# Will this change to a Trainium2 kernel pass its check?

The kernel runs 3 model parts in a row (mamba780, stable3, mt5d) on the 8 cores of one Trainium2 chip. It is written with Tile and Bass and kept as a source tree under src/, which a build step joins into one file. The check builds it, runs it in the instruction-level simulator with the race detector on, and compares the outputs with a reference. The source before the change passes.

## The change

~~~diff
--- a/src/main.py
+++ b/src/main.py
@@ -25,7 +25,7 @@
         arena = Arena(nc, stack)
         g = Program(tc, arena, Consts(arena.rest), Vectors(arena.rest), Stream(tc))
         m, s = MambaPlan(arena), StablePlan(arena)
-        t = DecoderPlan(arena, s.spare)
+        t = DecoderPlan(arena, s.spare, s.gaps)
         inboxes = [m.every, m.y0, s.every, t.x, t.rests, t.every1, t.every2, t.every3, t.last]
         stack.enter_context(nc.allow_non_contiguous_dma(reason="vectors along the partitions"))
         stack.enter_context(tc.manual_schedule(engines=ORDERED))
--- a/src/mt5d/plan.py
+++ b/src/mt5d/plan.py
@@ -1,14 +1,16 @@
 from src.common.arena import BF16, F32
 from src.mt5d import config as c
 class Plan:
-    def __init__(self, r, spare):
+    def __init__(self, r, spare, gaps):
         def take(region, name, shape, dtype):
             setattr(self, name, region.take("t_" + name, shape, dtype))
+        for region, names in zip(gaps, (("wq", "wk"), ("wv", "wck", "wcv"), ("wcq",))):
+            for name in names:
+                take(region, name, [128, c.KT, c.OWN if name.endswith("v") else c.QK], BF16)
         keys, values = r.keys.again(), r.values.again()
         for name, shape in (
-            ("wq", [128, c.KT, c.QK]), ("wk", [128, c.KT, c.QK]), ("wv", [128, c.KT, c.OWN]), ("wo", [c.OWN, 8, c.D]),
-            ("mem", [128, c.MT, c.D]), ("wck", [128, c.KT, c.QK]), ("wcv", [128, c.KT, c.OWN]), ("wcq", [128, c.KT, c.QK]),
-            ("wco", [c.OWN, 8, c.D]), ("wg", [128, c.KT, c.HID]), ("wu", [128, c.KT, c.HID]), ("wd", [128, c.HT, c.D]),
+            ("mem", [128, c.MT, c.D]), ("wo", [c.OWN, 8, c.D]), ("wco", [c.OWN, 8, c.D]),
+            ("wg", [128, c.KT, c.HID]), ("wu", [128, c.KT, c.HID]), ("wd", [128, c.HT, c.D]),
             ("x", [c.T, 8, c.OWN]), ("every1", [c.OWN, 8 * c.T]), ("every2", [c.OWN, 8 * c.T]),
             ("every3", [c.T, 8, c.OWN]), ("last", [c.T, 8, c.OWN]), ("rests", [c.T, 8, 224]),
         ):
--- a/src/schedule.py
+++ b/src/schedule.py
@@ -2,7 +2,6 @@
 from concourse import mybir
 import concourse.bass as bass
 from src.common import consts
-from src.common.clock import warm
 from src.common.tables import EXP_TANH, LOG_EXP, switch
 from src.mamba780 import conv, decay, finish, gate, links, mix
 from src.mamba780 import load as m_load
@@ -19,72 +18,68 @@
 INT32 = mybir.dt.int32
 def by_core(columns):
     return columns.rearrange("t (r c) -> t r c", r=8)
-def mamba(g, m, s, at, x, ins, outs, turns):
+def mamba(g, m, s, t, at, x, ins, outs, turns):
     nc = g.nc
     with g.section("mamba in"):
         at.x = g.stream.vectors("m_x", nc.scalar, [(m.x, m.x[:], ins["mamba780_x"][:, :])])
         at.early = g.stream.vectors("m_early", nc.scalar, m_load.early(m, ins))
+        at.rows = g.stream.vectors("rows", nc.scalar, g.vectors.loads)
         at.pid = nc.sync.partition_id()
         at.late = g.stream.vectors("m_late", nc.sync, m_load.late(m, ins, at.pid))
         m_load.weights(g, m, ins, at, at.pid)
-        at.rows = g.stream.vectors("rows", nc.sync, g.vectors.loads)
+        s_load.cache(g, s.k[:3], ins["stable3_k_past"])
         g.stream.vectors("s_vectors", nc.sync, s_load.vectors(s, ins))
-        s_load.cache(g, s.k[:3], ins["stable3_k_past"])
         switch(g, LOG_EXP)
         at.ready = consts.build(g)
         at.cleared = links.clear(g, m)
         masks.masks(g, s, at)
-        nc.tensor.wait_ge(g.pool.sem, at.ready["ones32"])
-        warm(g, 5, 14)
         conv.diagonals(g, m, at, range(3, 5), at.early, 7)
         m_norm.norm(g, m, at)
         decay.steps(g, m, at)
         switch(g, EXP_TANH)
         conv.diagonals(g, m, at, range(0, 3), at.late, 6)
         at.pair = conv.conv(g, m, at, m.w_pair, at.w_pair, (3, 2), (4, 5))
+        decay.fade(g, m, at)
         at.vectors = g.vectors.turn(g, at.rows, 7)
-        decay.fade(g, m, at)
         gate.gate(g, m, at)
         links.links(g, m, at)
         conv.skips(g, m, at)
         at.val = conv.conv(g, m, at, m.w_val, at.w_val, (0, 3), (6, 7))
         links.weighted(g, m, at)
         mix.mix(g, m, at)
+        nc.sync.wait_ge(g.dve.sem, at.mg)
+        s_load.head_weights(g, s, ins, at.pid)
+        s_load.rest_weights(g, s, ins, at.pid)
         mix.parts(g, m, at)
         switch(g, LOG_EXP)
     x.deal(m.every[:].bitcast(INT32), m.mine[:].bitcast(INT32), "R p S c -> S p R c")
     with g.section("turn a"):
-        turns.turn("ADADAD", 0)
+        turns.turn("ADADADAD")
+        s_load.cache(g, s.k[:4], ins["stable3_k_past"], 3)
     with g.section("mamba out"):
         finish.finish(g, m, at)
         nc.sync.wait_ge(g.dve.sem, at.arrived)
-        s_load.cache(g, s.k[:4], ins["stable3_k_past"], 3)
+        for names, tiles in ((("w_q", "w_k", "w_v"), (t.wq, t.wk, t.wv)), (("w_ck", "w_cv", "w_cq"), (t.wck, t.wcv, t.wcq))):
+            t_load.heads(g, ins, at.pid, names, tiles)
+        s_load.cache(g, s.k, ins["stable3_k_past"], 4)
+        s_load.projections(g, s, ins)
     x.gather(m.y0[:], m.y[:], "R p c -> S p R c")
     nc.gpsimd.dma_start(out=by_core(outs[0][:, :]), in_=m.y0[:])
     with g.section("turn b"):
-        turns.turn("ADADAD", 2)
+        turns.turn("ADADADADAD")
 def stable(g, m, s, t, at, x, ins, outs, turns):
     nc = g.nc
     with g.section("attention"):
         own = s_load.residual(g, s, m.y0, nc.gpsimd.partition_id())
         s_norm.stats(g, s, at, m.y0)
-        nc.sync.wait_ge(g.dve.sem, at.arrived)
-        turns.tickets = dict(enumerate(s_load.cache(g, s.k, ins["stable3_k_past"], 4), 8))
-        weights = s_load.projections(g, s, ins)
-        turns.turn("DA", 2)
+        turns.turn("DA")
         s_norm.norm(g, s, at, m.y0)
-        turns.turn("ADADADAD", 2)
-        project.project(g, s, at, range(0, 1), weights)
-        turns.turn("DADA", 0)
-        project.project(g, s, at, range(1, 3), weights)
-        turns.turn("DADA", 0)
-        project.project(g, s, at, range(3, 5), weights)
-        v_loads = s_load.cache(g, s.v[:5], ins["stable3_v_past"])
+        turns.turn("ADADADADAD")
+        project.project(g, s, at, range(0, 5))
+        v_loads = s_load.cache(g, s.v[:4], ins["stable3_v_past"])
+        nc.sync.wait_ge(*own)
         nc.sync.wait_ge(g.pe.sem, at.h_read)
-        s_load.head_weights(g, s, ins, at.pid)
-        nc.sync.wait_ge(*own)
-        nc.sync.wait_ge(g.dve.sem, at.h)
-        v_loads += s_load.cache(g, s.v, ins["stable3_v_past"], 5)
+        v_loads += s_load.cache(g, s.v, ins["stable3_v_past"], 4)
         values.clear(g, s, at)
         project.turn(g, s, at, 0)
         queries.queries(g, s, at)
@@ -109,40 +104,37 @@
             values.values(g, s, at, v_loads, n)
         values.new_weights(g, s, at)
         values.finish(g, s, at)
-        nc.sync.wait_ge(g.pe.sem, at.scored)
+    x.gather(s.every[:, :32 * sc.B].rearrange("p (r h b) -> p r h b", r=8, h=sc.HEADS), s.mix[:], "R p h b -> S p R h b")
+    with g.section("head out"):
+        prepare.prepare(g, t)
+        out.out(g, s, s.y_head, s.x_head, s.wo_head, 2, slice(0, sc.HEAD_OUT))
+        nc.sync.wait_ge(g.pe.sem, g.pe.n)
         t_load.rows(g, ins, "mem", t.mem)
-        t_load.heads(g, ins, at.pid, ("w_ck", "w_cv"), (t.wck, t.wcv))
-        t_load.heads(g, ins, at.pid, ("w_q", "w_k", "w_v"), (t.wq, t.wk, t.wv))
-    x.gather(s.every[:, :32 * sc.B].rearrange("p (r h b) -> p r h b", r=8, h=sc.HEADS), s.mix[:], "R p h b -> S p R h b")
+    x.gather(t.x[:], s.y_head[:], "R p c -> S p R c")
+def decoder(g, s, t, at, x, ins, outs):
+    nc = g.nc
+    every1, every2 = (e[:].rearrange("p (r t) -> p r t", r=8) for e in (t.every1, t.every2))
     src = source.Source(g, t)
     with g.section("source"):
-        prepare.prepare(g, t)
         src.turn("ADADAD")
-    with g.section("head out"):
-        out.out(g, s, s.y_head, s.x_head, s.wo_head, 2, sc.HEAD_OUT)
-    x.gather(t.x[:], s.y_head[:], "R p c -> S p R c")
+    with g.section("own attention"):
+        t_norm.norm(g, t, at, t.x, 0)
+        nc.sync.wait_ge(g.pe.sem, g.pe.n)
+        t_load.out_weights(g, ins, "w_o", t.wo)
+        t_load.out_weights(g, ins, "w_co", t.wco)
+        own_attention.projections(g, t, at)
+        own_attention.scores(g, t, at)
+        out.out(g, s, s.y_rest, s.x_rest, s.wo_rest, 1, slice(0, sc.MID_OUT))
+        own_attention.mix(g, t, at)
+    x.gather(every1, t.mix[:], "R p t -> S p R t")
     with g.section("source keys"):
         for half in range(2):
             src.keys(half)
         src.values()
-def decoder(g, s, t, at, x, ins, outs):
-    nc = g.nc
-    every1, every2 = (e[:].rearrange("p (r t) -> p r t", r=8) for e in (t.every1, t.every2))
-    with g.section("own attention"):
-        t_norm.norm(g, t, at, t.x, 0)
-        nc.sync.wait_ge(g.pe.sem, g.pe.n)
-        s_load.rest_weights(g, s, ins, at.pid)
-        t_load.out_weights(g, ins, "w_o", t.wo)
-        t_load.heads(g, ins, at.pid, ("w_cq",), (t.wcq,))
-        own_attention.projections(g, t, at)
-        own_attention.scores(g, t, at)
-        own_attention.mix(g, t, at)
-    x.gather(every1, t.mix[:], "R p t -> S p R t")
     with g.section("cross attention"):
         halves = add_out.add_out(g, t, at, t.every1, t.wo, t.x, t.x1)
         t_norm.norm(g, t, at, t.x1, 1, halves)
         nc.sync.wait_ge(g.pe.sem, g.pe.n)
-        t_load.out_weights(g, ins, "w_co", t.wco)
         for name, tile in (("w_gate", t.wg), ("w_up", t.wu), ("w_down", t.wd)):
             t_load.rows(g, ins, name, tile)
         q = t_norm.project(g, t, at, t.wcq, 3)
@@ -153,7 +145,7 @@
         cross_attention.mix(g, t, at)
     x.gather(every2, t.cmix[:], "R p t -> S p R t")
     with g.section("rest out"):
-        out.out(g, s, s.y_rest, s.x_rest, s.wo_rest, 2, sc.REST_OUT)
+        out.out(g, s, s.y_rest, s.x_rest, s.wo_rest, 2, slice(sc.MID_OUT, sc.REST_OUT))
     x.gather(t.rests[:], s.y_rest[:], "R p c -> S p R c")
     with g.section("forward"):
         halves = add_out.add_out(g, t, at, t.every2, t.wco, t.x1, t.x2)
@@ -179,7 +171,7 @@
     m.g_o = g.vectors.add(ins["mamba780_g_o"])
     t.gains = [g.vectors.add(ins["mt5d_" + name]) for name in ("g_a", "g_c", "g_m")]
     turns = keys.Keys(g, s)
-    mamba(g, m, s, at, x, ins, outs, turns)
+    mamba(g, m, s, t, at, x, ins, outs, turns)
     stable(g, m, s, t, at, x, ins, outs, turns)
     decoder(g, s, t, at, x, ins, outs)
 
--- a/src/stable3/keys.py
+++ b/src/stable3/keys.py
@@ -4,7 +4,6 @@
 class Keys:
     def __init__(self, g, p):
         self.g, self.p, self.count, self.free, self.turned, self.open = g, p, 0, [None, None], {}, None
-        self.tickets = {}
     def turn(self, engines, warm_bank=None):
         g = self.g
         nc, pe, act, dve = g.nc, g.pe, g.act, g.dve
@@ -14,9 +13,6 @@
         for letter in engines:
             tile, at = self.p.k[self.count // c.TURNS], self.count % c.TURNS
             flat = tile[:, 1024 * at:1024 * at + 1024]
-            for load in {0: (2 * (self.count // c.TURNS),), 2: (2 * (self.count // c.TURNS) + 1,)}.get(at, ()):
-                if load in self.tickets:
-                    nc.tensor.wait_ge(*self.tickets[load])
             side = self.count % 2
             ps = g.arena.bank(6 + side, BF16)
             if self.free[side]:
--- a/src/stable3/out.py
+++ b/src/stable3/out.py
@@ -3,11 +3,11 @@
 Alu = mybir.AluOpType
 def out(g, p, y, x, weights, bank, cols):
     nc, pe, dve = g.nc, g.pe, g.dve
-    ps = g.arena.bank(bank)[:, :cols]
+    ps = g.arena.bank(bank)[:, :cols.stop - cols.start]
     for i in range(32):
-        last = nc.tensor.matmul(ps, p.every[:, c.B * i:c.B * i + 128], weights[:, i, :], start=i == 0, stop=i == 31)
+        last = nc.tensor.matmul(ps, p.every[:, c.B * i:c.B * i + 128], weights[:, i, cols], start=i == 0, stop=i == 31)
     done = pe.up(last)
     nc.vector.wait_ge(pe.sem, done)
-    dve.up(nc.vector.tensor_tensor(y[:], ps[:c.B], x[:], Alu.add))
+    dve.up(nc.vector.tensor_tensor(y[:, cols], ps[:c.B], x[:, cols], Alu.add))
     g.finished(p.every, weights, y, x, g.arena.pairs[bank // 2])
 
--- a/src/stable3/plan.py
+++ b/src/stable3/plan.py
@@ -11,7 +11,7 @@
         self.w = [third.take(f"s_w{i}", [128, 3, c.GROUP, c.OWN], BF16) for i in range(c.KT // c.GROUP)]
         take(first, "wo_head", [c.HEAD, 32, c.HEAD_OUT], BF16)
         take(first, "wo_rest", [c.HEAD, 32, c.REST_OUT], BF16)
-        take(r.first.again(), "h", [128, c.D], BF16)
+        take(r.values.again(49920), "h", [128, c.D], BF16)
         take(second, "every", [c.HEAD, 32 * c.B + 32], BF16)
         for name, shape, dtype in (
             ("gb", [128, 2, c.KT], BF16), ("gain", [128, 2, c.KT], F32), ("turn", [c.B, 2, 2 * c.ROT], BF16),
@@ -40,4 +40,5 @@
         ):
             take(work, name, shape, dtype)
         self.spare = work
+        self.gaps = [second, first, r.rest]
 
--- a/src/stable3/project.py
+++ b/src/stable3/project.py
@@ -1,15 +1,12 @@
 from concourse import mybir
 from src.stable3 import config as c
 Act, Alu, Axis = mybir.ActivationFunctionType, mybir.AluOpType, mybir.AxisListType
-def project(g, p, at, groups, tickets):
+def project(g, p, at, groups):
     nc, pe, act, dve = g.nc, g.pe, g.act, g.dve
     if 0 in groups:
         nc.tensor.wait_ge(dve.sem, at.ht_dve)
         nc.tensor.wait_ge(act.sem, at.ht_act)
     for kt in range(c.GROUP * groups.start, c.GROUP * groups.stop):
-        if kt % c.GROUP == 0:
-            for ticket in tickets[kt // c.GROUP]:
-                nc.tensor.wait_ge(*ticket)
         tile = p.w[kt // c.GROUP]
         for i in range(3):
             last = nc.tensor.matmul(g.arena.bank(2 + i)[:c.B, :c.OWN], p.ht[:, kt, :], tile[:, i, kt % c.GROUP, :],
~~~

## Review

The diff moves the tile h in src/stable3/plan.py to r.values.again(49920) and adds the list gaps = [second, first, r.rest], from which six decoder weights (wq, wk, wv, wck, wcv, wcq) are now taken. Which regions do first, second, third and work come from, and which tiles lie in each of them?

~~~text
$ cat -n src/stable3/plan.py | sed -n '1,45p'
1	from src.common.arena import BF16, F32
2	from src.stable3 import config as c
3	class Plan:
4	    def __init__(self, r):
5	        def take(region, name, shape, dtype):
6	            tensor = region.take("s_" + name, shape, dtype)
7	            setattr(self, name, tensor)
8	        keys, values, first, second, third = (x.again() for x in (r.keys, r.values, r.first, r.second, r.third))
9	        self.k = [keys.take(f"s_k{i}", [128, c.IN_TILE * c.ROW], BF16) for i in range(c.PAIRS // c.IN_TILE)]
10	        self.v = [values.take(f"s_v{i}", [128, c.IN_TILE * c.ROW], BF16) for i in range(c.PAIRS // c.IN_TILE)]
11	        self.w = [third.take(f"s_w{i}", [128, 3, c.GROUP, c.OWN], BF16) for i in range(c.KT // c.GROUP)]
12	        take(first, "wo_head", [c.HEAD, 32, c.HEAD_OUT], BF16)
13	        take(first, "wo_rest", [c.HEAD, 32, c.REST_OUT], BF16)
14	        take(r.first.again(), "h", [128, c.D], BF16)
15	        take(second, "every", [c.HEAD, 32 * c.B + 32], BF16)
16	        for name, shape, dtype in (
17	            ("gb", [128, 2, c.KT], BF16), ("gain", [128, 2, c.KT], F32), ("turn", [c.B, 2, 2 * c.ROT], BF16),
18	            ("sums", [128, 3], F32), ("weights", [128, 3], F32), ("mean", [128, 1], F32), ("sq", [128, 2], F32), ("var", [128, 1], F32),
19	            ("log", [128, 1], F32), ("rstd", [128, 1], F32),
20	            ("ht", [128, c.KT, c.B], BF16), ("qk", [c.B, 2, c.OWN], BF16), ("straight", [c.B, 2, c.HEADS, 2 * c.ROT], F32), ("swap", [c.B, 2, c.HEADS, 2, c.ROT], F32),
21	            ("v_new", [c.B, c.OWN], BF16), ("s_new", [c.B, c.HEADS], F32),
22	            ("qt", [c.HEAD, c.B, c.HEADS], BF16), ("shift", [c.HEAD, 320], BF16),
23	            ("new", [128, c.THIRDS], F32), ("top", [128, c.THIRDS], F32), ("shift_by", [128, c.THIRDS], F32), ("total", [128, c.THIRDS], F32),
24	            ("p_new", [128, c.THIRDS], F32), ("inverse", [128, c.THIRDS], F32),
25	            ("by_seq", [c.B, 2, 16], F32),
26	            ("third", [c.B, c.THIRDS], F32),
27	            ("by_pair", [128, 16, 2], F32),
28	            ("by_head", [128, 2, 2], F32),
29	            ("by_side", [128, 2], F32),
30	            ("x_head", [c.B, c.HEAD_OUT], BF16), ("x_rest", [c.B, c.REST_OUT], BF16),
31	        ):
32	            take(r.rest, name, shape, dtype)
33	        work = r.third.again()
34	        for name, shape, dtype in (
35	            ("product", [c.B, c.HEADS, c.HEAD], F32), ("s_spread", [c.B, 2, 2, 16, 2], F32), ("qb", [128, 12, c.PAIRS, 2 * c.HEADS], BF16),
36	            ("mask", [128, c.LOW, 2, 16], F32), ("st", [128, c.THIRDS, c.SPAN], F32), ("e", [128, c.THIRDS, c.SPAN], BF16), ("p", [128, c.THIRDS, c.SPAN], BF16),
37	            ("pb", [128, c.THIRDS, c.LOW, c.IN_THIRD, 2 * c.HEADS], BF16), ("p_spread", [128, c.THIRDS, 32], F32),
38	            ("new_diag", [c.B, c.HEADS, c.B], BF16), ("mix", [c.HEAD, c.HEADS, c.B], BF16),
39	            ("y_head", [c.B, c.HEAD_OUT], BF16), ("y_rest", [c.B, c.REST_OUT], BF16),
40	        ):
41	            take(work, name, shape, dtype)
42	        self.spare = work
~~~

The regions come from an arena r: keys, values, first, second and third are taken again, wo_head and wo_rest lie in first, every in second, small tiles in r.rest and work in third. The import names src/common/arena.py. What are the sizes of these regions, what does again(offset) do, and does take refuse an overflow?

~~~text
$ cat -n src/common/arena.py | sed -n '1,60p'
1	from concourse import mybir
2	from src.common import memory
3	BF16, F32 = mybir.dt.bfloat16, mybir.dt.float32
4	BYTES = {BF16: 2, F32: 4}
5	class Region:
6	    def __init__(self, arena, start, end):
7	        self.arena, self.start, self.end, self.at = arena, start, end, start
8	    def again(self, skip=0):
9	        return Region(self.arena, self.start + skip, self.end)
10	    def take(self, name, shape, dtype, owner=None):
11	        count = BYTES[dtype]
12	        for n in shape[1:]:
13	            count *= n
14	        at = (self.at + 31) // 32 * 32
15	        assert at + count <= self.end, f"{name}: {at + count - self.end} bytes too many"
16	        self.at = at + count
17	        tensor = self.arena.nc.alloc_sbuf_tensor_at(name, list(shape), dtype, offset=self.arena.base + at)
18	        if owner is not None:
19	            owner.append(tensor)
20	        return tensor
21	class Arena:
22	    def __init__(self, nc, stack):
23	        self.nc = nc
24	        slab = stack.enter_context(nc.sbuf_tensor("arena", [128, memory.SIZE], mybir.dt.uint8))
25	        self.base = nc.lookup_mloc(slab).addr
26	        for name, (start, end) in memory.SPANS.items():
27	            setattr(self, name, Region(self, start, end))
28	        self.pairs = [nc.alloc_psum_tensor(f"pair{i}", [128, 1024], F32) for i in range(4)]
29	    def bank(self, i, dtype=F32):
30	        span = self.pairs[i // 2][:, 512 * (i % 2):512 * (i % 2) + 512]
31	        return span if dtype is F32 else span.bitcast(dtype)
~~~

The same listing of src/stable3/plan.py leaves shapes in config names. Which numbers do the three config files give for KT, OWN, QK, D, GROUP, PAIRS, ROW, IN_TILE, HEAD_OUT, MID_OUT, REST_OUT and the others used in the plans, and is MID_OUT of the diff defined anywhere?

~~~text
$ grep -rnE '^[A-Z_0-9, ]+ = |^    def take|\.again\(' src
src/main.py:12:CORES = ("core_a", "core_b", "hbm")
src/stable3/config.py:1:B = 96
src/stable3/config.py:2:PAIRS = B // 2
src/stable3/config.py:3:D = 2560
src/stable3/config.py:4:INNER, REPEAT = 1536, 1024
src/stable3/config.py:5:KT = D // 128
src/stable3/config.py:6:GROUP = 4
src/stable3/config.py:7:HEADS = 4
src/stable3/config.py:8:HEAD = 80
src/stable3/config.py:9:ROT = 10
src/stable3/config.py:10:LOW = 8
src/stable3/config.py:11:ROW = HEAD * LOW
src/stable3/config.py:12:OWN = HEADS * HEAD
src/stable3/config.py:13:EPS = 1e-6
src/stable3/config.py:14:SCALE = 0.111803399
src/stable3/config.py:15:HEAD_OUT, MID_OUT, TAIL_OUT = 96, 96, 128
src/stable3/config.py:16:REST_OUT = MID_OUT + TAIL_OUT
src/stable3/config.py:17:THIRDS, IN_THIRD = 3, 16
src/stable3/config.py:18:SPAN = 32 * LOW
src/stable3/config.py:19:HIDE = -1e30
src/stable3/config.py:20:IN_TILE = 8
src/stable3/config.py:21:IN_LOAD = 4
src/stable3/config.py:22:TURNS = IN_TILE * ROW // 1024
src/stable3/config.py:23:CUTS = []
src/stable3/plan.py:8:        keys, values, first, second, third = (x.again() for x in (r.keys, r.values, r.first, r.second, r.third))
src/stable3/plan.py:14:        take(r.first.again(), "h", [128, c.D], BF16)
src/stable3/plan.py:33:        work = r.third.again()
src/mamba780/config.py:1:D = 1536
src/mamba780/config.py:2:KT = D // 128
src/mamba780/config.py:3:OWN = 3072 // 8
src/mamba780/config.py:4:INNER = 3072
src/mamba780/config.py:5:TILES = OWN // 128
src/mamba780/config.py:6:HEADS = 6
src/mamba780/config.py:7:TAPS = 4
src/mamba780/config.py:8:OUT = D // 8
src/mamba780/config.py:9:PART = OUT + 2
src/mamba780/config.py:10:EPS = 1e-5
src/mamba780/plan.py:6:        work = r.values.again()
src/mamba780/plan.py:10:        first, second = r.first.again(), r.second.again()
src/mamba780/plan.py:33:        inbox = r.values.again(55040)
(73 lines in all)
~~~

Line 15 of src/common/arena.py asserts on overflow, again(skip) restarts a region at its start plus skip, and src/stable3/config.py line 15 defines MID_OUT as 96. The region bounds come from memory.SPANS, not yet seen. Which tiles do the lines of src/mamba780/plan.py, found by the again() list, place in values, first, second and third?

~~~text
$ cat -n src/mamba780/plan.py | sed -n '1,50p'
1	from src.common.arena import BF16, F32
2	from src.mamba780 import config as c
3	class Plan:
4	    def __init__(self, r):
5	        self.tensors = []
6	        work = r.values.again()
7	        def take(region, name, shape, dtype):
8	            tensor = region.take("m_" + name, shape, dtype, self.tensors)
9	            setattr(self, name, tensor)
10	        first, second = r.first.again(), r.second.again()
11	        take(first, "w_pair", [128, c.KT, 256], BF16)
12	        take(first, "w_val", [128, c.KT, c.OWN], BF16)
13	        take(first, "w_z", [128, c.KT, c.OWN], BF16)
14	        take(second, "w_o", [128, c.TILES, c.D], BF16)
15	        for name, shape, dtype in (
16	            ("x", [128, c.D], BF16), ("x_own", [128, c.OUT], BF16), ("w_dt", [128, c.KT, c.HEADS], BF16),
17	            ("g_a", [128, c.KT], BF16), ("skip", [128, c.HEADS], BF16),
18	            ("dt_bias", [128, c.HEADS], BF16), ("a_log", [128, c.HEADS], BF16), ("taps", [c.TAPS, 5 * 128], BF16),
19	            ("xt", [128, c.KT, 128], BF16), ("junk", [128, c.D], BF16), ("ssq", [128, 1], F32), ("rstd", [128, 1], F32),
20	            ("log", [128, 1], F32), ("rdiag", [128, 128], F32), ("rb", [128, 128], F32),
21	            ("z", [128, c.HEADS], F32), ("z_abs", [128, c.HEADS], F32), ("z_exp", [128, c.HEADS], F32), ("z_log", [128, c.HEADS], F32),
22	            ("dt", [128, c.HEADS], F32), ("ea", [128, c.HEADS], F32), ("adt", [128, c.HEADS], F32),
23	            ("adt_up", [128, c.HEADS, 128], F32), ("fade", [128, c.HEADS, 128], BF16),
24	            ("taps_t", [128, 5 * c.TAPS], F32), ("tap_diag", [128, 5, c.TAPS, 128], BF16), ("skip_diag", [128, c.TILES, 128], BF16),
25	            ("wide", [128, 5, 3 + 128], BF16), ("tanh", [128, 5, 128], F32), ("ut", [128, 5, 128], BF16),
26	            ("gm", [128, 128], BF16), ("link", [128, c.HEADS, 128], BF16), ("vd", [128, c.HEADS, 128], BF16),
27	            ("gate", [128, c.TILES, 128], F32), ("gate_tanh", [128, c.TILES, 128], F32), ("sg", [128, c.TILES, 128], F32),
28	            ("sgo", [128, c.TILES, 128], F32), ("m", [128, c.TILES, 128], BF16), ("mg", [128, c.TILES, 128], BF16),
29	            ("m2", [128, c.TILES, 128], BF16), ("mine", [128, 8, c.PART], BF16),
30	            ("sq", [128, 1], F32), ("sq_log", [128, 1], F32), ("r2", [128, 1], F32), ("y", [128, c.OUT], BF16),
31	        ):
32	            take(work, name, shape, dtype)
33	        inbox = r.values.again(55040)
34	        take(inbox, "every", [128, 8, c.PART], BF16)
35	        take(inbox, "y0", [128, 8, c.OUT], BF16)
~~~

Line 26 of src/common/arena.py takes the regions from memory.SPANS, and src/mt5d/config.py was cut from the earlier listing. What are the spans, sizes and decoder constants in src/common/memory.py and src/mt5d/config.py?

~~~text
$ grep -rnE 'SPANS|SIZE|"(rest|keys|values|first|second|third)"|^(KT|OWN|QK|HID|HT|MT|D|T|S|B|HEADS|HEAD|[A-Z]+, [A-Z, ]+) = [0-9A-Z/* (),+]+$|\("[a-z]+", [0-9]+\)' src
src/stable3/config.py:1:B = 96
src/stable3/config.py:3:D = 2560
src/stable3/config.py:4:INNER, REPEAT = 1536, 1024
src/stable3/config.py:5:KT = D // 128
src/stable3/config.py:7:HEADS = 4
src/stable3/config.py:8:HEAD = 80
src/stable3/config.py:12:OWN = HEADS * HEAD
src/stable3/plan.py:26:            ("third", [c.B, c.THIRDS], F32),
src/mamba780/config.py:1:D = 1536
src/mamba780/config.py:2:KT = D // 128
src/mamba780/config.py:3:OWN = 3072 // 8
src/mamba780/config.py:6:HEADS = 6
src/common/arena.py:24:        slab = stack.enter_context(nc.sbuf_tensor("arena", [128, memory.SIZE], mybir.dt.uint8))
src/common/arena.py:26:        for name, (start, end) in memory.SPANS.items():
src/common/memory.py:1:SIZE = 211968
src/common/memory.py:2:SPANS = {
src/common/memory.py:3:    "keys": (0, 61440),
src/common/memory.py:4:    "values": (61440, 122976),
src/common/memory.py:5:    "first": (122976, 147552),
src/common/memory.py:6:    "second": (147552, 156864),
src/common/memory.py:7:    "third": (156864, 195264),
src/common/memory.py:8:    "rest": (195264, 211968),
src/mt5d/config.py:1:T = 96
src/mt5d/config.py:2:D = 768
src/mt5d/config.py:3:KT = D // 128
src/mt5d/config.py:6:MT = MEM // 128
src/mt5d/config.py:7:QK = 128
src/mt5d/config.py:8:OWN = 96
src/mt5d/config.py:9:HT = 2
src/mt5d/config.py:10:HID = 128 * HT
~~~

The diff splits s_load.rest_weights and head_weights, k loads and v loads over other places. schedule.py before the change shows the queues and the waits around them. What stands in src/schedule.py lines 76 to 125, where the stable part issues some of the loads and waits that the diff moves?

~~~text
$ cat -n src/schedule.py | sed -n '76,125p'
76	        turns.turn("ADADADAD", 2)
77	        project.project(g, s, at, range(0, 1), weights)
78	        turns.turn("DADA", 0)
79	        project.project(g, s, at, range(1, 3), weights)
80	        turns.turn("DADA", 0)
81	        project.project(g, s, at, range(3, 5), weights)
82	        v_loads = s_load.cache(g, s.v[:5], ins["stable3_v_past"])
83	        nc.sync.wait_ge(g.pe.sem, at.h_read)
84	        s_load.head_weights(g, s, ins, at.pid)
85	        nc.sync.wait_ge(*own)
86	        nc.sync.wait_ge(g.dve.sem, at.h)
87	        v_loads += s_load.cache(g, s.v, ins["stable3_v_past"], 5)
88	        values.clear(g, s, at)
89	        project.turn(g, s, at, 0)
90	        queries.queries(g, s, at)
91	        project.turn(g, s, at, 1)
92	        project.product(g, s, at)
93	        softmax.new_scores(g, s, at)
94	        scored = []
95	        for n in range(sc.THIRDS):
96	            if n == 2:
97	                scores.rows(g, s, at, 0, scored[0])
98	            scores.scores(g, s, at, turns, n)
99	            scored.append(at.scored)
100	        softmax.powers(g, s, at, 0)
101	        scores.rows(g, s, at, 1, scored[1])
102	        softmax.weights(g, s, at, 0)
103	        softmax.powers(g, s, at, 1)
104	        scores.rows(g, s, at, 2, scored[2])
105	        softmax.weights(g, s, at, 1)
106	        softmax.powers(g, s, at, 2)
107	        softmax.weights(g, s, at, 2)
108	        for n in range(sc.THIRDS):
109	            values.values(g, s, at, v_loads, n)
110	        values.new_weights(g, s, at)
111	        values.finish(g, s, at)
112	        nc.sync.wait_ge(g.pe.sem, at.scored)
113	        t_load.rows(g, ins, "mem", t.mem)
114	        t_load.heads(g, ins, at.pid, ("w_ck", "w_cv"), (t.wck, t.wcv))
115	        t_load.heads(g, ins, at.pid, ("w_q", "w_k", "w_v"), (t.wq, t.wk, t.wv))
116	    x.gather(s.every[:, :32 * sc.B].rearrange("p (r h b) -> p r h b", r=8, h=sc.HEADS), s.mix[:], "R p h b -> S p R h b")
117	    src = source.Source(g, t)
118	    with g.section("source"):
119	        prepare.prepare(g, t)
120	        src.turn("ADADAD")
121	    with g.section("head out"):
122	        out.out(g, s, s.y_head, s.x_head, s.wo_head, 2, sc.HEAD_OUT)
123	    x.gather(t.x[:], s.y_head[:], "R p c -> S p R c")
124	    with g.section("source keys"):
125	        for half in range(2):
~~~

The printed lines gave the bounds of memory.SPANS and the plans, so s.h at 49920 to 55040 of values meets v[4] and v[5], wq and wk meet m.w_o, wo_head and wo_rest meet m.w_pair, m.w_val and m.w_z. Hazards: these overlays, the dropped tickets, at.mg and PSUM banks. Where are section, Stream, at.mg, at.arrived and at.h_read defined, and which lines start DMAs?

~~~text
$ grep -rnE 'def section|class (Stream|Program)|at\.(mg|arrived|h_read|h|ht_dve|ht_act|sgo|sg)\b|\.dma_start|g\.stream\.(load|bulk|copy|run|dma|rows)' src
src/stable3/norm.py:10:    sums = at.arrived = dve.up(nc.vector.tensor_reduce(p.sums[:], x.rearrange("p (i c) -> p i c", i=3), Axis.X, Alu.add))
src/stable3/norm.py:28:        at.h = dve.up(nc.vector.tensor_scalar(p.h[:, out], x[:, cols], p.mean[:], p.rstd[:], Alu.add, Alu.mult))
src/stable3/norm.py:29:    nc.tensor.wait_ge(dve.sem, at.h)
src/stable3/norm.py:36:        at.h_read = pe.up(turned)
src/stable3/norm.py:37:        (nc.scalar if bank == 1 else nc.vector).wait_ge(pe.sem, at.h_read)
src/stable3/norm.py:41:                at.ht_act = act.up(nc.scalar.activation(p.ht[:, kt, :], src, Act.Identity, scale=gain, bias=bias))
src/stable3/norm.py:43:                at.ht_dve = dve.up(nc.vector.tensor_scalar(p.ht[:, kt, :], src, gain, bias, Alu.mult, Alu.add))
src/stable3/project.py:7:        nc.tensor.wait_ge(dve.sem, at.ht_dve)
src/stable3/project.py:8:        nc.tensor.wait_ge(act.sem, at.ht_act)
src/stable3/load.py:17:            tickets[i].append(g.stream.load(tile, tile[:, j], rows))
src/stable3/load.py:24:        tickets.append(g.stream.load(tiles[first // c.IN_TILE], tile[:, at:at + c.IN_LOAD, :], rows))
src/stable3/load.py:28:    g.stream.load(p.wo_head, p.wo_head[:], rows[:, :, bass.ds(pid * c.HEAD_OUT, c.HEAD_OUT)])
src/stable3/load.py:31:    g.stream.load(p.wo_rest, p.wo_rest[:, :, :c.MID_OUT], rows[:, :, bass.ds(pid * c.MID_OUT + 768, c.MID_OUT)])
src/stable3/load.py:32:    g.stream.load(p.wo_rest, p.wo_rest[:, :, c.MID_OUT:], rows[:, :, bass.ds(pid * c.TAIL_OUT + c.INNER, c.TAIL_OUT)])
src/mamba780/mix.py:16:    nc.vector.wait_ge(dve.sem, at.sg)
src/mamba780/mix.py:17:    at.mg = dve.up(nc.vector.tensor_tensor(p.mg[:], ps, p.sgo[:], Alu.mult))
src/mamba780/mix.py:25:    nc.tensor.wait_ge(dve.sem, at.mg)
src/mamba780/gate.py:20:    at.sg = dve.up(nc.vector.tensor_tensor(p.sgo[:], p.sg[:], p.g_o.unsqueeze(2).to_broadcast(shape), Alu.mult))
src/mamba780/finish.py:8:    sq = at.arrived = dve.up(nc.vector.tensor_reduce(p.sq[:], p.every[:, :, c.OUT:].bitcast(F32).rearrange("p r c -> p (r c)"), Axis.X, Alu.add))
src/mamba780/load.py:23:    at.w_pair = g.stream.load(p.w_pair, p.w_pair[:], u[:, :, c.INNER:])
src/mamba780/load.py:24:    at.w_z = g.stream.load(p.w_z, p.w_z[:], ins["mamba780_w_z"].rearrange("(p k) c -> p k c", k=c.KT))
src/mamba780/load.py:25:    at.w_val = g.stream.load(p.w_val, p.w_val[:], u[:, :, bass.ds(pid * c.OWN, c.OWN)])
src/mamba780/load.py:26:    at.w_o = g.stream.load(p.w_o, p.w_o[:], ins["mamba780_w_o"].rearrange("(j p) c -> p j c", p=128))
src/schedule.py:60:        nc.sync.wait_ge(g.dve.sem, at.arrived)
src/schedule.py:63:    nc.gpsimd.dma_start(out=by_core(outs[0][:, :]), in_=m.y0[:])
src/schedule.py:71:        nc.sync.wait_ge(g.dve.sem, at.arrived)
src/schedule.py:83:        nc.sync.wait_ge(g.pe.sem, at.h_read)
src/schedule.py:86:        nc.sync.wait_ge(g.dve.sem, at.h)
src/schedule.py:170:    nc.sync.dma_start(out=by_core(outs[1][:, :768]), in_=t.x[:])
src/schedule.py:171:    nc.sync.dma_start(out=by_core(outs[1][:, 768:1536]), in_=t.rests[:, :, :sc.MID_OUT])
src/schedule.py:172:    nc.sync.dma_start(out=by_core(outs[1][:, 1536:]), in_=t.rests[:, :, sc.MID_OUT:])
src/schedule.py:176:    nc.sync.dma_start(out=by_core(outs[2][:, :]), in_=t.last[:])
src/common/section.py:8:class Program:
src/common/section.py:13:    def section(self, name):
src/common/stream.py:2:class Stream:
src/common/stream.py:14:        self.nc.sync.dma_start(out=out, in_=source).then_inc(sem, 16)
src/common/stream.py:22:            engine.dma_start(out=out, in_=source).then_inc(sem, 16)
src/mt5d/load.py:10:        tickets += [g.stream.load(tile, tile[:, :, :64], rows[:, :, bass.ds(a, 64)]),
src/mt5d/load.py:11:                    g.stream.load(tile, tile[:, :, 64:], rows[:, :, bass.ds(first, count)])]
src/mt5d/load.py:15:    return [g.stream.load(tile, tile[:, 0::2, :], blocks[:96]),
(43 lines in all)
~~~

The grep showed at.mg set by src/mamba780/mix.py line 17, at.arrived by src/mamba780/finish.py line 8, at.h_read by src/stable3/norm.py line 36, and loads going through g.stream.load on nc.sync. Lines 8 and 13 of src/common/section.py hold Program and section. Does a section wait for the loads of the tiles, now that the tickets are dropped?

~~~text
$ cat -n src/common/section.py | sed -n '1,50p'
1	class Count:
2	    def __init__(self, tc, name):
3	        self.sem, self.n = tc.alloc_semaphore(name), 0
4	    def up(self, instruction):
5	        instruction.then_inc(self.sem, 1)
6	        self.n += 1
7	        return self.n
8	class Program:
9	    def __init__(self, tc, arena, consts, vectors, stream):
10	        self.tc, self.nc, self.arena, self.consts, self.vectors, self.stream = tc, tc.nc, arena, consts, vectors, stream
11	        self.pe, self.act, self.dve, self.pool = (Count(tc, n) for n in ("pe", "act", "dve", "pool"))
12	        self.open = None
13	    def section(self, name):
14	        return Section(self, name)
15	    def finished(self, *tensors):
16	        for count in (self.pe, self.act, self.dve, self.pool):
17	            if count.n:
18	                self.open.done.setdefault((count.sem, count.n), []).extend(t[:] for t in tensors)
19	class Section:
20	    def __init__(self, program, name):
21	        self.program, self.done = program, {}
22	        self.guard = program.tc.tile_critical(name=name, done=self.done)
23	    def __enter__(self):
24	        p = self.program
25	        for count in (p.pe, p.act, p.dve, p.pool):
26	            count.n = 0
27	        p.open = self
28	        p.stream.enter(self.done)
29	        self.guard.__enter__()
30	        return self
31	    def __exit__(self, *error):
32	        self.program.open = None
33	        return self.guard.__exit__(*error)
~~~

Lines 22 to 30 of src/common/section.py show that a section zeroes the four engine counts, calls p.stream.enter(self.done) and enters tile_critical with that done map; the wait on loads is not shown there. Does src/common/stream.py, where class Stream stands at line 2, enter every load in the done map, so that a later section waits for it, and which semaphore does a load use?

~~~text
$ cat -n src/common/stream.py | sed -n '1,40p'
1	DEPTH = 8
2	class Stream:
3	    def __init__(self, tc):
4	        self.tc, self.nc = tc, tc.nc
5	        self.ring = [tc.alloc_semaphore(f"load{i}") for i in range(DEPTH)]
6	        self.counts, self.issued, self.done = [0] * DEPTH, 0, None
7	    def enter(self, done):
8	        self.counts, self.done = [0] * DEPTH, done
9	    def load(self, tensor, out, source):
10	        slot = self.issued % DEPTH
11	        sem = self.ring[slot]
12	        if self.counts[slot]:
13	            self.nc.sync.wait_ge(sem, self.counts[slot])
14	        self.nc.sync.dma_start(out=out, in_=source).then_inc(sem, 16)
15	        self.issued += 1
16	        self.counts[slot] += 16
17	        self.done[(sem, self.counts[slot])] = [tensor[:]]
18	        return sem, self.counts[slot]
19	    def vectors(self, name, engine, loads, *sources):
20	        sem, count = self.tc.alloc_semaphore(name), 16 * len(loads)
21	        for _, out, source in loads:
22	            engine.dma_start(out=out, in_=source).then_inc(sem, 16)
23	        self.done[(sem, count)] = [t[:] for t in {id(t): t for t in [*sources, *(t for t, _, _ in loads)]}.values()]
24	        return sem, count
~~~

Lines 9 to 18 of src/common/stream.py put every load into the section's done map, so tickets matter within one section, and a slot of the 8 is waited for before its reuse within the section. Two hazards remain: schedule.py drops PE's wait for at.ready ones32, and wcq adds 1536 bytes to r.rest. Who waits for ready, and what else takes memory from rest?

~~~text
$ grep -rnE 'ready\[|at\.ready|\.take\(|take\(r\.|take\(r,|take\(rest|pool\.sem|for name in|spare' src
src/main.py:28:        t = DecoderPlan(arena, s.spare)
src/stable3/norm.py:30:    nc.vector.wait_ge(pool.sem, at.gain)
src/stable3/norm.py:31:    nc.scalar.wait_ge(pool.sem, at.gain)
src/stable3/masks.py:7:    nc.vector.wait_ge(pool.sem, at.ready["ident32"])
src/stable3/masks.py:17:    nc.gpsimd.wait_ge(pool.sem, filled)
src/stable3/project.py:24:    nc.vector.wait_ge(g.pool.sem, at.sin)
src/stable3/plan.py:6:            tensor = region.take("s_" + name, shape, dtype)
src/stable3/plan.py:9:        self.k = [keys.take(f"s_k{i}", [128, c.IN_TILE * c.ROW], BF16) for i in range(c.PAIRS // c.IN_TILE)]
src/stable3/plan.py:10:        self.v = [values.take(f"s_v{i}", [128, c.IN_TILE * c.ROW], BF16) for i in range(c.PAIRS // c.IN_TILE)]
src/stable3/plan.py:11:        self.w = [third.take(f"s_w{i}", [128, 3, c.GROUP, c.OWN], BF16) for i in range(c.KT // c.GROUP)]
src/stable3/plan.py:14:        take(r.first.again(), "h", [128, c.D], BF16)
src/stable3/plan.py:32:            take(r.rest, name, shape, dtype)
src/stable3/plan.py:42:        self.spare = work
src/stable3/softmax.py:38:    nc.vector.wait_ge(pool.sem, at.pb_zero)
src/mamba780/norm.py:7:    nc.tensor.wait_ge(pool.sem, at.ready["ident"])
src/mamba780/norm.py:21:    nc.scalar.wait_ge(pool.sem, at.ready["ident"])
src/mamba780/norm.py:26:    nc.vector.wait_ge(pool.sem, at.ready["after32"])
src/mamba780/links.py:30:    nc.vector.wait_ge(pool.sem, at.cleared)
src/mamba780/plan.py:8:            tensor = region.take("m_" + name, shape, dtype, self.tensors)
src/mamba780/conv.py:8:    nc.tensor.wait_ge(g.pool.sem, at.ready["ident"])
src/mamba780/conv.py:47:    nc.tensor.wait_ge(g.pool.sem, at.cleared)
src/schedule.py:34:        at.ready = consts.build(g)
src/schedule.py:37:        nc.tensor.wait_ge(g.pool.sem, at.ready["ones32"])
src/schedule.py:180:    t.gains = [g.vectors.add(ins["mt5d_" + name]) for name in ("g_a", "g_c", "g_m")]
src/common/consts.py:8:            return region.take(name, shape, dtype, self.tensors)
src/common/consts.py:24:        filled = ready[name] = pool.up(nc.gpsimd.memset(out, 1.0))
src/common/consts.py:26:            nc.gpsimd.wait_ge(pool.sem, filled)
src/common/consts.py:27:            ready[name] = pool.up(nc.gpsimd.affine_select(out, out, [[sign, 128]], compare, 0.0, base=0, channel_multiplier=-sign))
src/common/vectors.py:5:        self.rows = region.take("vector_rows", [ROWS, 128], BF16)
src/common/vectors.py:6:        self.columns = region.take("vector_columns", [128, ROWS], F32)
src/mt5d/plan.py:4:    def __init__(self, r, spare):
src/mt5d/plan.py:6:            setattr(self, name, region.take("t_" + name, shape, dtype))
src/mt5d/plan.py:22:            take(spare, name, shape, BF16)
src/mt5d/prepare.py:9:    nc.gpsimd.wait_ge(pool.sem, cleared)
src/build.py:189:    for name in ["src.main", *LOADED]:
src/build.py:193:    for name in order:
~~~

src/mamba780/norm.py line 7 and conv.py line 8 make PE wait for ident, but the listing shows no other PE wait for ones32; rest also holds consts and two vector tiles, whose sizes were not shown. Where is ones32 built relative to after32, who uses it, and which lines use PSUM bank 0 or 1 or pair 0, as the moved out.out does?

~~~text
$ grep -rnE 'ones32|after32|ident32|^ROWS|def (projections|heads)\(|bank\([01]\b|bank\((half|side|bank|i|n)|pairs\[(0|half|bank)|^MEM|"[a-z0-9]+", \[128, [0-9]+\]' src
src/stable3/norm.py:33:        ps = g.arena.bank(bank, BF16)
src/stable3/norm.py:44:    g.finished(y0, p.mean, p.h, p.rstd, p.gain, p.ht, k.ident, g.arena.pairs[0], g.arena.pairs[2])
src/stable3/queries.py:16:        out = g.arena.bank(side)[:, :c.HEADS * c.B]
src/stable3/queries.py:24:    g.finished(p.qk, p.qt, p.shift, p.qb, k.ident, g.arena.pairs[0], g.arena.pairs[2])
src/stable3/masks.py:6:    ident = k.ident32[:]
src/stable3/masks.py:7:    nc.vector.wait_ge(pool.sem, at.ready["ident32"])
src/stable3/masks.py:21:    g.finished(p.by_seq, p.third, p.by_pair, p.by_head, p.by_side, p.shift, p.weights, k.ident32)
src/stable3/values.py:17:    ps = g.arena.bank(1)[:c.B, :c.HEADS]
src/stable3/values.py:21:    at.new_diag = dve.up(nc.vector.tensor_tensor(p.new_diag[:], k.ident32[:c.B, :c.B].unsqueeze(1).to_broadcast(shape), ps.unsqueeze(2).to_broadcast(shape), Alu.mult))
src/stable3/values.py:22:    g.finished(p.p_spread, p.by_pair, p.p_new, p.by_head, p.new_diag, k.ident32, g.arena.pairs[0])
src/stable3/plan.py:18:            ("sums", [128, 3], F32), ("weights", [128, 3], F32), ("mean", [128, 1], F32), ("sq", [128, 2], F32), ("var", [128, 1], F32),
src/stable3/plan.py:19:            ("log", [128, 1], F32), ("rstd", [128, 1], F32),
src/stable3/load.py:11:def projections(g, p, ins):
src/stable3/softmax.py:7:    ps = g.arena.bank(0)[:, :c.THIRDS]
src/stable3/softmax.py:13:    g.finished(p.s_spread, p.third, p.new, p.by_side, p.mask, g.arena.pairs[0])
src/stable3/out.py:6:    ps = g.arena.bank(bank)[:, :cols]
src/stable3/out.py:12:    g.finished(p.every, weights, y, x, g.arena.pairs[bank // 2])
src/mamba780/mix.py:27:        ps = g.arena.bank(bank)[:, :2 * c.OUT]
src/mamba780/norm.py:10:        ps = g.arena.bank(half, BF16)
src/mamba780/norm.py:26:    nc.vector.wait_ge(pool.sem, at.ready["after32"])
src/mamba780/norm.py:28:    diag = dve.up(nc.vector.tensor_scalar(p.rdiag[:], k.ident32[:], p.rstd[:], None, Alu.mult))
src/mamba780/norm.py:31:    done = pe.up(nc.tensor.matmul(ps, k.ones32[:], p.rdiag[:], start=True, stop=True))
src/mamba780/norm.py:34:    g.finished(p.x, p.xt, p.g_a, p.junk, p.ssq, p.log, p.rstd, p.rdiag, p.rb, k.ident, k.ident32, k.ones32, k.eps5, *g.arena.pairs[:2])
src/mamba780/decay.py:32:        ps = g.arena.bank(bank)[:, :128 * n]
src/mamba780/decay.py:33:        done = pe.up(nc.tensor.matmul(ps, k.after32[:], p.adt_up[:, first:first + n, :].rearrange("p h t -> p (h t)"), start=True, stop=True))
src/mamba780/decay.py:36:    g.finished(p.adt_up, p.fade, k.after32, g.arena.pairs[0])
src/mamba780/plan.py:19:            ("xt", [128, c.KT, 128], BF16), ("junk", [128, c.D], BF16), ("ssq", [128, 1], F32), ("rstd", [128, 1], F32),
src/mamba780/plan.py:20:            ("log", [128, 1], F32), ("rdiag", [128, 128], F32), ("rb", [128, 128], F32),
src/mamba780/plan.py:26:            ("gm", [128, 128], BF16), ("link", [128, c.HEADS, 128], BF16), ("vd", [128, c.HEADS, 128], BF16),
src/mamba780/plan.py:30:            ("sq", [128, 1], F32), ("sq_log", [128, 1], F32), ("r2", [128, 1], F32), ("y", [128, c.OUT], BF16),
src/mamba780/conv.py:7:    tp = g.arena.bank(bank, BF16)
src/mamba780/conv.py:24:    g.finished(p.taps, p.taps_t, p.tap_diag, k.ident, g.arena.pairs[bank // 2])
src/mamba780/conv.py:36:    ps = g.arena.bank(banks[0])[:, :128 * n].rearrange("p (m t) -> p m t", m=n)
src/mamba780/conv.py:48:    ps = g.arena.bank(banks[1])[:, :128 * n].rearrange("p (m t) -> p m t", m=n)
src/mamba780/conv.py:57:    g.finished(p.ut, p.tanh, p.wide, p.tap_diag, p.rb, p.xt, weights, g.arena.pairs[banks[0] // 2], g.arena.pairs[banks[1] // 2])
src/mamba780/finish.py:7:    ps = g.arena.bank(0)[:, :c.OUT]
src/mamba780/finish.py:19:    g.finished(p.every, p.sq, p.sq_log, p.r2, p.y, p.x_own, k.ident, k.eps5, g.arena.pairs[0])
src/schedule.py:37:        nc.tensor.wait_ge(g.pool.sem, at.ready["ones32"])
src/common/clock.py:4:    k, out = g.consts, g.arena.bank(bank)[:, :COLUMNS]
src/common/clock.py:6:        g.nc.tensor.matmul(out, k.ident[:], k.ones32[:].bitcast(BF16), start=True, stop=True)
(74 lines in all)
~~~

src/mamba780/norm.py lines 26 to 31 make PE's ones32 product follow DVE's wait for after32; the build order was not printed. Line 12 of src/stable3/out.py finishes pair 0 for bank 1, in the middle of own attention. Which PSUM banks do projections, scores and mix of the diff's own_attention use around it, and who waits before bank 1 is overwritten?

~~~text
$ cat -n src/mt5d/own_attention.py | sed -n '1,80p'
1	from concourse import mybir
2	from src.common.arena import BF16
3	from src.mt5d import config as c
4	from src.mt5d.norm import project, queries, spread
5	Act, Alu, Axis = mybir.ActivationFunctionType, mybir.AluOpType, mybir.AxisListType
6	def projections(g, p, at):
7	    nc, k, pe, act, dve = g.nc, g.consts, g.pe, g.act, g.dve
8	    q = project(g, p, at, p.wq, 3)
9	    keys = project(g, p, at, p.wk, 4)
10	    ps = g.arena.bank(5)[:c.T, :c.OWN]
11	    for kt in range(c.KT):
12	        last = nc.tensor.matmul(ps, p.xt[:, kt, :], p.wv[:, kt, :], start=kt == 0, stop=kt == c.KT - 1)
13	    v = pe.up(last)
14	    spread(g, p, at)
15	    queries(g, p, at, q, 3)
16	    nc.vector.wait_ge(pe.sem, keys)
17	    at.kt = dve.up(nc.vector.tensor_tensor(p.kt[:], g.arena.bank(4)[:, :c.T], p.rb[:], Alu.mult))
18	    nc.scalar.wait_ge(pe.sem, v)
19	    nc.scalar.wait_ge(act.sem, at.rstd)
20	    for i, cols in enumerate((slice(0, 64), slice(64, 96))):
21	        at.v = act.up(nc.scalar.activation(p.v[:, i, cols], ps[:, cols], Act.Copy, scale=p.rstd[:]))
22	    g.finished(p.wq, p.wk, p.wv, p.xt, p.qt, p.kt, p.v, p.rb, p.rstd, *g.arena.pairs[1:3])
23	def scores(g, p, at):
24	    nc, k, pe, act, dve = g.nc, g.consts, g.pe, g.act, g.dve
25	    ps = g.arena.bank(6)[:c.T, :2 * c.T].rearrange("p (i r) -> p i r", i=2)
26	    nc.tensor.matmul(ps, k.ident[:c.T, :c.T], p.hide[:], start=True, stop=False, skip_group_check=True)
27	    nc.tensor.wait_ge(dve.sem, at.kt)
28	    for i in range(2):
29	        last = nc.tensor.matmul(ps[:, i, :], p.qt[:, i, :], p.kt[:], start=False, stop=i == 1, skip_group_check=True)
30	    scored = pe.up(last)
31	    nc.vector.wait_ge(pe.sem, scored)
32	    top = dve.up(nc.vector.tensor_reduce(p.top[:], ps, Axis.X, Alu.max))
33	    nc.vector.wait_ge(dve.sem, top)
34	    bias = dve.up(nc.vector.tensor_scalar(p.bias[:], p.top[:], -c.SCALE, None, Alu.mult))
35	    nc.scalar.wait_ge(dve.sem, bias)
36	    for i in range(2):
37	        at.e = act.up(nc.scalar.activation(p.e[:, i, :], ps[:, i, :], Act.Exp, bias=p.bias[:, i:i + 1], scale=c.SCALE, accum_out=p.total[:, i:i + 1]))
38	    g.finished(p.hide, p.qt, p.kt, p.top, p.bias, p.e, p.total, k.ident, g.arena.pairs[3])
39	def mix(g, p, at):
40	    nc, k, pe, act, dve = g.nc, g.consts, g.pe, g.act, g.dve
41	    nc.vector.wait_ge(act.sem, at.e)
42	    inverse = dve.up(nc.vector.reciprocal(p.inverse[:], p.total[:]))
43	    nc.vector.wait_ge(dve.sem, inverse)
44	    pt = g.arena.bank(7, BF16)[:c.T, :2 * c.T]
45	    for i in range(2):
46	        scaled = dve.up(nc.vector.tensor_scalar(p.p[:, i, :], p.e[:, i, :], p.inverse[:, i:i + 1], None, Alu.mult))
47	        nc.tensor.wait_ge(dve.sem, scaled)
48	        last = nc.tensor.transpose(pt[:, c.T * i:c.T * i + c.T], p.p[:, i, :], k.ident[:c.T, :c.T])
49	    turned = pe.up(last)
50	    nc.vector.wait_ge(pe.sem, turned)
51	    copied = dve.up(nc.vector.tensor_copy(p.pt[:], pt))
52	    nc.tensor.wait_ge(dve.sem, copied)
53	    nc.tensor.wait_ge(act.sem, at.v)
54	    mix = g.arena.bank(3)[:c.OWN, :c.T]
55	    for i in range(2):
56	        last = nc.tensor.matmul(mix, p.v[:, i, :], p.pt[:, c.T * i:c.T * i + c.T], start=i == 0, stop=i == 1)
57	    mixed = pe.up(last)
58	    nc.vector.wait_ge(pe.sem, mixed)
59	    dve.up(nc.vector.tensor_copy(p.mix[:], mix))
60	    g.finished(p.e, p.total, p.inverse, p.p, p.pt, p.v, p.mix, k.ident, g.arena.pairs[1], g.arena.pairs[3])
~~~

The module own_attention uses banks 3 to 7 in its printed lines, evacuates bank 6 through DVE and ACT, and names no bank 0 or 1, so out.out in bank 1 meets none of them; t_norm's banks were not printed. Open remain the build order of the consts, the fill of rest and the remainder of src/mt5d/plan.py. Does the changed kernel pass the check?

## Verdict

1. The change loads weights earlier, drops tickets, moves s.h and takes decoder weights from gaps. 2. Bytes: second ends 9312 bytes after its start; every takes 6208, wq and wk 3072 more, 9280. First holds 24576; wo_head 6144 and wo_rest 14336 leave 4096 for 3840. s.h at 49920 to 55040 ends where m.every begins. 3. s.h meets v[4] and v[5]: both now load after own and at.h_read. norm.py line 29 puts PE's read behind at.h, so the dropped wait is implied. 4. wo_head and wo_rest overwrite w_pair, w_val and w_z: sync waits for at.mg (mix.py line 17), behind at.sg; that this follows those PE reads is likely, from the order in schedule.py. wq to wcv wait for at.arrived in finish. 5. Dropped tickets: stream.py line 17 enters each load in the section's done map; k[3], k[4], k[5] and s.w are loaded two sections before their first readers. 6. The dropped ones32 wait: norm.py lines 26 to 31 put DVE's after32 wait before the product; that ones32 is built first is likely but unread. 7. out.out in bank 1: own_attention's printed banks are 3 to 7. 8. Open: fill of rest, the t_norm banks, the rest of mt5d/plan.py, tile_critical itself. The largest risk is the overlay in step 4, and it likely holds.

Forecast: passes.

## The check

~~~text
tile_stack_mamba780_stable3_mt5d.py: 43 modules, 1513 lines
Relative error of output 0 in the simulator: 3.768e-03
Relative error of output 1 in the simulator: 4.822e-03
Relative error of output 2 in the simulator: 7.800e-03
1 passed
~~~

## What the pass rests on

The check passed with the changed kernel, which the last look did not explain. The overlay of wo_head and wo_rest on m.w_pair, m.w_val and m.w_z rests on one wait of the diff, for at.mg on nc.sync. How do the lines of src/schedule.py around it stand now, and what is ordered before it on nc.sync and on PE?

~~~text
$ cat -n src/schedule.py | sed -n '21,72p'
21	def mamba(g, m, s, t, at, x, ins, outs, turns):
22	    nc = g.nc
23	    with g.section("mamba in"):
24	        at.x = g.stream.vectors("m_x", nc.scalar, [(m.x, m.x[:], ins["mamba780_x"][:, :])])
25	        at.early = g.stream.vectors("m_early", nc.scalar, m_load.early(m, ins))
26	        at.rows = g.stream.vectors("rows", nc.scalar, g.vectors.loads)
27	        at.pid = nc.sync.partition_id()
28	        at.late = g.stream.vectors("m_late", nc.sync, m_load.late(m, ins, at.pid))
29	        m_load.weights(g, m, ins, at, at.pid)
30	        s_load.cache(g, s.k[:3], ins["stable3_k_past"])
31	        g.stream.vectors("s_vectors", nc.sync, s_load.vectors(s, ins))
32	        switch(g, LOG_EXP)
33	        at.ready = consts.build(g)
34	        at.cleared = links.clear(g, m)
35	        masks.masks(g, s, at)
36	        conv.diagonals(g, m, at, range(3, 5), at.early, 7)
37	        m_norm.norm(g, m, at)
38	        decay.steps(g, m, at)
39	        switch(g, EXP_TANH)
40	        conv.diagonals(g, m, at, range(0, 3), at.late, 6)
41	        at.pair = conv.conv(g, m, at, m.w_pair, at.w_pair, (3, 2), (4, 5))
42	        decay.fade(g, m, at)
43	        at.vectors = g.vectors.turn(g, at.rows, 7)
44	        gate.gate(g, m, at)
45	        links.links(g, m, at)
46	        conv.skips(g, m, at)
47	        at.val = conv.conv(g, m, at, m.w_val, at.w_val, (0, 3), (6, 7))
48	        links.weighted(g, m, at)
49	        mix.mix(g, m, at)
50	        nc.sync.wait_ge(g.dve.sem, at.mg)
51	        s_load.head_weights(g, s, ins, at.pid)
52	        s_load.rest_weights(g, s, ins, at.pid)
53	        mix.parts(g, m, at)
54	        switch(g, LOG_EXP)
55	    x.deal(m.every[:].bitcast(INT32), m.mine[:].bitcast(INT32), "R p S c -> S p R c")
56	    with g.section("turn a"):
57	        turns.turn("ADADADAD")
58	        s_load.cache(g, s.k[:4], ins["stable3_k_past"], 3)
59	    with g.section("mamba out"):
60	        finish.finish(g, m, at)
61	        nc.sync.wait_ge(g.dve.sem, at.arrived)
62	        for names, tiles in ((("w_q", "w_k", "w_v"), (t.wq, t.wk, t.wv)), (("w_ck", "w_cv", "w_cq"), (t.wck, t.wcv, t.wcq))):
63	            t_load.heads(g, ins, at.pid, names, tiles)
64	        s_load.cache(g, s.k, ins["stable3_k_past"], 4)
65	        s_load.projections(g, s, ins)
66	    x.gather(m.y0[:], m.y[:], "R p c -> S p R c")
67	    nc.gpsimd.dma_start(out=by_core(outs[0][:, :]), in_=m.y0[:])
68	    with g.section("turn b"):
69	        turns.turn("ADADADADAD")
70	def stable(g, m, s, t, at, x, ins, outs, turns):
71	    nc = g.nc
72	    with g.section("attention"):
~~~

The printed line 17 of src/mamba780/mix.py sets at.mg from ps and sgo, while the source of ps was not shown. Which wait ties ps to PE, and do the lines after it read any of m.w_pair, m.w_val or m.w_z?

~~~text
$ cat -n src/mamba780/mix.py | sed -n '1,45p'
1	from concourse import mybir
2	from src.common.arena import F32
3	from src.mamba780 import config as c
4	Act, Alu = mybir.ActivationFunctionType, mybir.AluOpType
5	def mix(g, p, at):
6	    nc, pe, act, dve = g.nc, g.pe, g.act, g.dve
7	    ps = g.arena.bank(4)[:, :c.OWN].rearrange("p (m t) -> p m t", m=c.TILES)
8	    nc.tensor.wait_ge(dve.sem, at.skip)
9	    nc.tensor.wait_ge(dve.sem, at.vd)
10	    for m in range(c.TILES):
11	        nc.tensor.matmul(ps[:, m, :], p.skip_diag[:, m, :], p.ut[:, m, :], start=True, stop=False)
12	        for e in range(2):
13	            last = nc.tensor.matmul(ps[:, m, :], p.vd[:, 2 * m + e, :], p.link[:, 2 * m + e, :], start=False, stop=e == 1)
14	    done = pe.up(last)
15	    nc.vector.wait_ge(pe.sem, done)
16	    nc.vector.wait_ge(dve.sem, at.sg)
17	    at.mg = dve.up(nc.vector.tensor_tensor(p.mg[:], ps, p.sgo[:], Alu.mult))
18	    m = dve.up(nc.vector.tensor_tensor(p.m[:], ps, p.sg[:], Alu.mult))
19	    nc.scalar.wait_ge(dve.sem, m)
20	    at.m2 = act.up(nc.scalar.activation(p.m2[:], p.m[:], Act.Square))
21	    g.finished(p.skip_diag, p.ut, p.vd, p.link, p.mg, p.m, p.m2, p.sg, p.sgo, g.arena.pairs[2])
22	def parts(g, p, at):
23	    nc, k, pe, act, dve = g.nc, g.consts, g.pe, g.act, g.dve
24	    nc.tensor.wait_ge(*at.w_o)
25	    nc.tensor.wait_ge(dve.sem, at.mg)
26	    for i, bank in enumerate((0, 1, 2, 3)):
27	        ps = g.arena.bank(bank)[:, :2 * c.OUT]
28	        for m in range(c.TILES):
29	            last = nc.tensor.matmul(ps, p.mg[:, m, :], p.w_o[:, m, 2 * c.OUT * i:2 * c.OUT * (i + 1)], start=m == 0, stop=m == c.TILES - 1)
30	        done = pe.up(last)
31	        out, count, copy = p.mine[:, 2 * i:2 * i + 2, :c.OUT], *((act, nc.scalar.copy) if i % 2 else (dve, nc.vector.tensor_copy))
32	        (nc.scalar if i % 2 else nc.vector).wait_ge(pe.sem, done)
33	        count.up(copy(out, ps.rearrange("p (s c) -> p s c", s=2)))
34	    ps = g.arena.bank(5)[:, :1]
35	    nc.tensor.wait_ge(act.sem, at.m2)
36	    for m in range(c.TILES):
37	        last = nc.tensor.matmul(ps, p.m2[:, m, :], k.ones[:], start=m == 0, stop=m == c.TILES - 1)
38	    done = pe.up(last)
39	    nc.vector.wait_ge(pe.sem, done)
40	    dve.up(nc.vector.tensor_copy(p.mine[:, :, c.OUT:].bitcast(F32), ps.unsqueeze(1).to_broadcast([128, 8, 1])))
41	    g.finished(p.w_o, p.mg, p.m2, p.mine, k.ones, *g.arena.pairs[:3])
~~~

Lines 14 to 17 of src/mamba780/mix.py tie ps to PE's done and so at.mg to all earlier PE work in order, and parts reads m.w_o with none of the three overlaid weights. Line 50 of src/schedule.py is the wait ahead of head_weights and rest_weights on nc.sync. Does the kernel fail when just this wait is taken away?

The wait for at.mg on nc.sync guards m.w_pair, m.w_val and m.w_z in region first. wo_head and wo_rest lie on the same bytes, and at.mg comes from DVE after PE's products with these weights. Without it, nc.sync has just the waits of the load ring, which follow earlier loads and no reader, so the DMAs of wo_head and wo_rest can write while PE has still to read the mamba weights. The check should report a RaceCondition, or a read of bytes last written through s_wo_head or s_wo_rest.

~~~diff
--- a/src/schedule.py
+++ b/src/schedule.py
@@ -47,7 +47,6 @@
         at.val = conv.conv(g, m, at, m.w_val, at.w_val, (0, 3), (6, 7))
         links.weighted(g, m, at)
         mix.mix(g, m, at)
-        nc.sync.wait_ge(g.dve.sem, at.mg)
         s_load.head_weights(g, s, ins, at.pid)
         s_load.rest_weights(g, s, ins, at.pid)
         mix.parts(g, m, at)
~~~

The check fails with a data race between the DMA into wo_head or wo_rest and PE's read of m.w_pair, m.w_z or m.w_val; a message of conflicting bytes is the likely alternative.

~~~text
tile_stack_mamba780_stable3_mt5d.py: 43 modules, 1512 lines
E   concourse.bass_interp.WorkerRaceCondition: Worker process crashed during simulation: 1 (exit code 1), 2 (exit code 1), 3 (exit code 1), 4 (exit code 1), 5 (exit code 1), 6 (exit code 1), 7 (exit code 1), 8 (exit code 1)
E   Worker 1 raised bass_rust.RaceCondition: Single-core race (core 0)
E   WRITE(timed_kernel/s_wo_head_172) without proper synchronization with prior op READ(timed_kernel/m_w_pair_104) which is PE instruction #31, but this WRITE is only synchronized with PE instructions through #0. The current op is SDMA packets on HWDGE queue of SP (qSPDynamicHW) engines 0,1,2,3,4,5,6,7,8,9,10,11,12,13,14,15 (#19 on engine 0).
E   Prior Instruction I-445 :  PE Matmult wait:S[load0]>=16 out=[dt.float32@pair2_set:[[1024, 128], [1, 128]]] in=[dt.bfloat16@timed_kernel/m_xt_116_set:[[1536, 128], [1, 128]], dt.bfloat16@timed_kernel/m_w_pair_104_set:[[3072, 128], [1, 128]]] start_tensor_calc=True stop_tensor_calc=False tile_size=(128, 128) tile_position=(0, 0)  layer=timed_kernel
E   Current Instruction I-642 :  SP DMACopy out=[dt.bfloat16@timed_kernel/s_wo_head_172_set:[[3072, 80], [96, 32], [1, 96]], R64[SP_bcreg0_lo:SP_bcreg0_hi]] in=[dt.bfloat16@stable3_w_o_set:R[SP_tmp_3460][[2560, 80], [204800, 32], [1, 96]], R64[SP_bcreg0_lo:SP_bcreg0_hi]] queue=qSPDynamicHW mode=Copy oob_is_err=True cce_op=AluOpType.bypass single_packet=False ant_dge_precooked=True  update:S[load2]+=16 layer=timed_kernel
E   Prior READ AP: PhysicalAccessPattern(ap=[[3072, 128], [1, 128]], offset=0, dtype=dt.bfloat16, dynamic_ap_info=None, memref='timed_kernel/m_w_pair_104', memsetref='timed_kernel/m_w_pair_104_set', shape_register=None, bass_ap=None)
E   Current WRITE AP: PhysicalAccessPattern(ap=[[3072, 80], [96, 32], [1, 96]], offset=0, dtype=dt.bfloat16, dynamic_ap_info=None, memref='timed_kernel/s_wo_head_172', memsetref='timed_kernel/s_wo_head_172_set', shape_register=None, bass_ap=None)
E   Shadow view of prior READ:138
E   Shadow view of current WRITE:426
E   Prior Instruction Traceback:
E     File "test_sim_stack_mamba780_stable3_mt5d.py", line 1161, in test_tile_stack_mamba780_stable3_mt5d
E       _rtest()
E     File "test_sim_stack_mamba780_stable3_mt5d.py", line 867, in test_tile_stack_mamba780_stable3_mt5d
E       _ret = tile_stack_mamba780_stable3_mt5d_kernel(tc, ins, outs)
E     File "src/main.py:33, in tile_stack_mamba780_stable3_mt5d_kernel
E       schedule__run(g, m, s, t, common_exchange__Exchange(cc), ins, outs)
E     File "src/schedule.py:173, in schedule__run
E       schedule__mamba(g, m, s, t, at, x, ins, outs, turns)
E     File "src/schedule.py:41, in schedule__mamba
E       at.pair = mamba780_conv__conv(g, m, at, m.w_pair, at.w_pair, (3, 2), (4, 5))
E     File "src/mamba780/conv.py:40, in mamba780_conv__conv
E       last = nc.tensor.matmul(ps[:, m, :], weights[:, kt, 128 * m:128 * m + 128], p.xt[:, kt, :], start=kt == 0, stop=kt == mamba780_config__KT - 1)
E   Current Instruction Traceback:
E     File "test_sim_stack_mamba780_stable3_mt5d.py", line 1161, in test_tile_stack_mamba780_stable3_mt5d
E       _rtest()
E     File "test_sim_stack_mamba780_stable3_mt5d.py", line 867, in test_tile_stack_mamba780_stable3_mt5d
E       _ret = tile_stack_mamba780_stable3_mt5d_kernel(tc, ins, outs)
E     File "src/main.py:33, in tile_stack_mamba780_stable3_mt5d_kernel
E       schedule__run(g, m, s, t, common_exchange__Exchange(cc), ins, outs)
E     File "src/schedule.py:173, in schedule__run
E       schedule__mamba(g, m, s, t, at, x, ins, outs, turns)
E     File "src/schedule.py:50, in schedule__mamba
E       stable3_load__head_weights(g, s, ins, at.pid)
E     File "src/stable3/load.py:28, in stable3_load__head_weights
E       g.stream.load(p.wo_head, p.wo_head[:], rows[:, :, stable3_load__bass.ds(pid * stable3_config__HEAD_OUT, stable3_config__HEAD_OUT)])
E     File "src/common/stream.py:14, in load
E       self.nc.sync.dma_start(out=out, in_=source).then_inc(sem, 16)
E   caused by RuntimeError: in instruction I-642: OpDebugInfo(OpDebugInfoData { op_name: None, tensorizer_id: None, filename: Some("tile_stack_mamba780_stable3_mt5d.py"), lineno: Some(136), bass_funcname: Some("common_stream__Stream.load"), kernel_name: Some("test_tile_stack_mamba780_stable3_mt5d:timed_kernel"), 
E   (The other workers' errors are in this exception's `raised`, and on stderr.)
1 failed
~~~

## Why

In the changed src/schedule.py, nc.sync waits for at.mg before it loads wo_head and wo_rest, which share bytes of region first with m.w_pair, m.w_val and m.w_z. DVE raises that count at src/mamba780/mix.py line 17, after waiting for PE's done count; PE's product with m.w_pair comes earlier, at src/schedule.py line 41. With that wait removed, worker 1 raised RaceCondition: the write of s_wo_head against PE's read of m_w_pair. The run isolates the wait for that pair; it does not separately show m.w_val, m.w_z, wo_rest or the other overlays.

In these versions, the load of wo_head held where nc.sync first waited, in the same section, for a count behind PE's reads of an earlier tile on those bytes (at.h_read for s.h before the change, at.mg for m.w_pair after it), and raced where at.mg was dropped.

Read before the verdict: src/stable3/plan.py:1-45, src/common/arena.py:1-60, src/mamba780/plan.py:1-50, src/schedule.py:76-125, src/common/section.py:1-50, src/common/stream.py:1-40, src/mt5d/own_attention.py:1-80.
